# Will this change to a Trainium2 kernel pass its check?

The kernel runs 3 model parts in a row (unet, mamba780, pythia1b) on the 8 cores of one Trainium2 chip. It is written with Tile and Bass and kept as a source tree under src/, which a build step joins into one file. The check builds it, runs it in the instruction-level simulator with the race detector on, and compares the outputs with a reference. The source before the change passes.

## The change

~~~diff
--- a/src/mamba/layer.py
+++ b/src/mamba/layer.py
@@ -2,26 +2,21 @@
 from src.common.exchange import gather, scatter
 from src.mamba import prep, project, rows, setup, tail
 from src.mamba.config import CH, GROUP
-WORDS = mybir.dt.int32
 ROWS = "rows"
 def enter(k):
-    prep.run(k)
     setup.blank(k)
 def body(k):
     project.run(k)
 def share(k):
     a = k.arena
     tail.partial(k)
-    gather(k.tc, [(a["ma.pays"][:, :, :].bitcast(WORDS), a["ma.pay"][:, :].bitcast(WORDS), "R p n -> S p R n", None)])
+    words = mybir.dt.int32
+    gather(k.tc, [(a["ma.pays"][:, :, :].bitcast(words), a["ma.pay"][:, :].bitcast(words), "R p n -> S p R n", None)])
     prep.wrap(k)
-    def fill(s, part):
-        if not part:
-            rows.squares(k, s)
-        rows.partial(k, s, *((0, 9), (9, 12))[part])
-    tail.finish(k, fill)
+    tail.finish(k, lambda s: rows.partial(k, s, 0, 12))
 def exchange_rows(k):
-    part, parts = (k.arena[n][:, :, :].bitcast(WORDS) for n in ("ma.part", "ma.parts"))
-    scatter(k.tc, parts, part.rearrange("p s x -> p (s x)"), "R p (S x) -> S p R x", stream=ROWS)
+    a = k.arena
+    scatter(k.tc, a["ma.parts"][:, :, :], a["ma.part"][:, :, :, :].rearrange("p s i c -> p (s i c)"), "R p (S x) -> S p R x", stream=ROWS)
 def finish_rows(k, s):
     rows.finish(k, s, k.vpid)
 def last(k):
--- a/src/mamba/mix.py
+++ b/src/mamba/mix.py
@@ -1,6 +1,6 @@
 from concourse import mybir
 from src.common.pe import turn as turn_tiles
-from src.mamba.config import POS, SEG, TAIL
+from src.mamba.config import POS, SEG, VAL
 from src.mamba.plan import G_O
 ALU = mybir.AluOpType
 TURN, SUM = (2, 3), (6, 7, 2)
@@ -27,16 +27,20 @@
             out = a.bank[SUM[m]][64 * b : 64 * b + 64, 128 * i : POS]
             ins = T.matmul(out, lhsT=vd[:, i, 64 * head : 64 * head + 64], rhs=fade[:, head, SEG[i] : SEG[i + 1]], start=i == 0, stop=i == 2)
     s.sums.append(s.pe.up(ins))
-def gate(k, s, m, gated, tail):
+def gate(k, s, m, gated):
     nc, a = k.nc, k.arena
-    V, A, cols = nc.vector, nc.scalar, slice(POS - TAIL, POS) if tail else slice(0, POS)
-    uc, sg, col = (a["ma." + n] for n in ("uc", "sg", "col"))
-    y, y2, yg = (a[f"ma.{n}{'t' if tail else ''}"][:, m, :] for n in ("y", "y2", "yg"))
+    V, A = nc.vector, nc.scalar
+    uc, sg, y, y2, yg, col = (a["ma." + n] for n in ("uc", "sg", "y", "y2", "yg", "col"))
     s.pe.hold(V, s.sums[m])
-    s.dve.up(V.scalar_tensor_tensor(out=y2, in0=uc[:, m, cols], scalar=a["ma.skip"][:, m : m + 1], in1=a.bank[SUM[m]][:, cols], op0=ALU.mult, op1=ALU.add))
+    s.dve.up(V.scalar_tensor_tensor(out=y2[:, m, :], in0=uc[:, m, :], scalar=a["ma.skip"][:, m : m + 1], in1=a.bank[SUM[m]][:, 0:POS], op0=ALU.mult, op1=ALU.add))
     s.dve.chain(V)
     s.act.hold(V, gated[m])
-    s.dve.hold(A, s.dve.up(V.tensor_tensor(out=y, in0=y2, in1=sg[:, m, cols], op=ALU.mult)))
-    s.act.up(A.activation(out=y2, in_=y, func=mybir.ActivationFunctionType.Square))
-    s.act.up(A.activation(out=yg, in_=y, func=mybir.ActivationFunctionType.Copy, scale=col[:, G_O + m : G_O + m + 1]))
+    n = s.dve.up(V.tensor_tensor(out=y[:, m, :], in0=y2[:, m, :], in1=sg[:, m, :], op=ALU.mult))
+    s.dve.hold(A, n)
+    if m < VAL - 1:
+        s.act.up(A.activation(out=y2[:, m, :], in_=y[:, m, :], func=mybir.ActivationFunctionType.Square))
+    else:
+        s.dve.chain(V)
+        s.dve.up(V.tensor_tensor(out=y2[:, m, :], in0=y[:, m, :], in1=y[:, m, :], op=ALU.mult))
+    s.act.up(A.activation(out=yg[:, m, :], in_=y[:, m, :], func=mybir.ActivationFunctionType.Copy, scale=col[:, G_O + m : G_O + m + 1]))
 
--- a/src/mamba/plan.py
+++ b/src/mamba/plan.py
@@ -1,7 +1,6 @@
 from src.common.arena import BF16, F32
-from src.mamba.config import GROUP, IN, MINE, POS, TAIL, VAL
+from src.mamba.config import IN, MINE, POS, VAL
 ROWS = 35
-SQUARES = 3 * GROUP
 G_A, G_O, TAP = 0, 12, 15
 def tap(m, j):
     return TAP + 3 * j + m if m < VAL else TAP + 12 + 2 * j + m - VAL
@@ -21,12 +20,11 @@
         "u", at,
         ("ma.R3", [96, POS], BF16), ("ma.run", [6, POS], F32), ("ma.lo", [6, POS], BF16), ("ma.dtb", [128, 6], F32),
         ("ma.ss", [128, 3, 3], F32), ("ma.rs", [128, 3], F32), ("ma.dt", [128, 3, 6], F32), ("ma.dta", [128, 3, 6], F32), ("ma.d3", [128, 3, 18], BF16), ("ma.nrun", [128, 3, 6], F32),
-        ("ma.res", [128, 12, 24], BF16), ("ma.mid", [128, 12, 24], F32), ("ma.tot", [128, TAIL], F32), ("ma.rms", [128, 3], F32), ("xp", [128, 16, 24], BF16),
-        ("ma.pay", [128, 336], BF16), ("ma.pays", [128, 8, 336], BF16),
+        ("ma.res", [128, 12, 24], BF16), ("ma.mid", [128, 12, 24], F32), ("ma.tot", [128, 27], F32), ("xp", [128, 16, 24], BF16),
+        ("ma.pay", [128, 342], BF16), ("ma.pays", [128, 8, 342], BF16),
     )
-    a.pack("u", 32768, ("ma.part", [128, 8, SQUARES + 6], BF16), *((f"ma.y1s{i}", [128, 192], BF16) for i in range(3)))
-    a.pack("u", 32768, *((f"ma.{n}t", [128, VAL, TAIL], BF16) for n in ("y", "y2", "yg")))
+    a.pack("u", 32768, ("ma.part", [128, 8, 3, 192], BF16), *((f"ma.y1s{i}", [128, 192], BF16) for i in range(3)))
     a.pack("u", 32768, ("ma.half", [128, 4, 576], BF16), ("ma.total", [128, 576], F32))
-    a.pack("w2", 0, ("ma.parts", [128, 8, SQUARES + 6], BF16))
+    a.pack("w2", 0, ("ma.parts", [128, 8, 576], BF16))
     a.pack("u", 32768 + 2560 + 1536 + 1536 + 3072 + 4608 + 2048 + 1568, *((f"ma.y1.{i}", [128, 1536], BF16) for i in range(3)))
 
--- a/src/mamba/prep.py
+++ b/src/mamba/prep.py
@@ -7,71 +7,69 @@
 ACT = mybir.ActivationFunctionType
 RES, SCALE = 5, 6
 CUT = 768
-def run(k):
+def run(k, s):
     nc, a = k.nc, k.arena
     T, A, V = nc.tensor, nc.scalar, nc.vector
     y0, h, ss, rs, junk, col, res, ident = [a[f"y0.{i}"] for i in range(3)], *(a["ma." + n] for n in ("h", "ss", "rs", "junk", "col", "res")), a["ident"]
-    with k.sections.open("ma.prep") as s:
-        def squares(i):
-            s.act.chain(A)
-            s.act.up(A.activation(out=junk[:, 0:CUT], in_=y0[i][:, 0:CUT], func=ACT.Square, accum_out=ss[:, i, 0:1]))
-            s.act.chain(A)
-            s.act.up(A.activation(out=junk[:, 0:256], in_=y0[i][:, 0:256], func=ACT.Square, accum_out=ss[:, i, 1:2]))
-            x = y0[i][:, CUT:1280]
-            s.dve.chain(V)
-            s.dve.up(V.scalar_tensor_tensor(out=junk[:, CUT:1280], in0=x, scalar=1.0, in1=x, op0=ALU.mult, op1=ALU.mult, accum_out=ss[:, i, 2:3]))
-        for i in range(3):
-            for c in range(10):
-                at = 384 * (c % 2) + 128 * i
-                ins = T.transpose(out=a.half(c // 2)[:, at : at + 128], in_=y0[i][:, 128 * c : 128 * c + 128], identity=ident[:, :])
-            turned = s.pe.up(ins)
-            if i < 2:
-                squares(i)
+    def squares(i):
+        s.act.chain(A)
+        s.act.up(A.activation(out=junk[:, 0:CUT], in_=y0[i][:, 0:CUT], func=ACT.Square, accum_out=ss[:, i, 0:1]))
+        s.act.chain(A)
+        s.act.up(A.activation(out=junk[:, 0:256], in_=y0[i][:, 0:256], func=ACT.Square, accum_out=ss[:, i, 1:2]))
+        x = y0[i][:, CUT:1280]
+        s.dve.chain(V)
+        s.dve.up(V.scalar_tensor_tensor(out=junk[:, CUT:1280], in0=x, scalar=1.0, in1=x, op0=ALU.mult, op1=ALU.mult, accum_out=ss[:, i, 2:3]))
+    for i in range(3):
         for c in range(10):
-            ins = T.transpose(out=a.half(RES)[:, 32 * c : 32 * c + 32], in_=y0[2][96:128, 128 * c : 128 * c + 128], identity=ident[96:128, 96:128])
-        kept = s.pe.up(ins)
-        busy(k, s, 12)
-        squares(2)
-        s.pe.hold(A, turned)
-        s.pe.hold(V, turned)
-        def keep(b):
-            if b == 0:
-                s.dve.up(V.tensor_copy(out=h[:, 0:2, :], in_=a.half(0)[:, 0 : 2 * POS].rearrange("p (c t) -> p c t", t=POS)))
-            for c in (2 * b, 2 * b + 1) if b else ():
-                src, gain = a.half(b)[:, 384 * (c % 2) : 384 * (c % 2) + POS], col[:, G_A + c : G_A + c + 1]
-                if b < 4:
-                    s.dve.up(V.tensor_scalar(out=h[:, c, :], in0=src, scalar1=gain, scalar2=None, op0=ALU.mult))
-                else:
-                    s.act.up(A.activation(out=h[:, c, :], in_=src, func=ACT.Copy, scale=gain))
-        squared = s.act.n
-        keep(4)
-        keep(0)
-        keep(1)
-        s.act.hold(V, squared)
-        s.dve.chain(V)
-        s.dve.up(V.tensor_reduce(out=rs[:, :], in_=ss[:, :, :], axis=mybir.AxisListType.X, op=ALU.add))
-        s.dve.hold(nc.gpsimd)
-        rsqrt(k, s, rs[:, :], rs[:, :], EPS, 1.0 / CH)
-        s.pool.done(rs)
-        keep(2)
-        keep(3)
-        s.act.done(h, *a.bank[0:5])
-        s.dve.done(h, *a.bank[0:5])
-        s.pe.hold(V, kept)
-        tail = a.half(RES)[:, 0:320].rearrange("p (c t) -> p c t", t=32)
-        s.dve.up(V.tensor_copy(out=res[:, 0:10, :], in_=tail[:, :, 8:32]))
-        s.dve.up(V.tensor_copy(out=res[:, 10:12, :], in_=tail[:, 0:2, 8:32]))
-        s.dve.owns(res, junk, ss)
-        for c in (s.pe, s.act, s.dve):
-            c.owns(*y0)
-        s.pe.owns(*a.bank[0:6])
-        s.dve.owns(a.bank[RES])
-        s.pe.owns(ident)
-        s.act.owns(col, junk, ss)
-        s.dve.owns(col)
+            at = 384 * (c % 2) + 128 * i
+            ins = T.transpose(out=a.half(c // 2)[:, at : at + 128], in_=y0[i][:, 128 * c : 128 * c + 128], identity=ident[:, :])
+        turned = s.pe.up(ins)
+        if i < 2:
+            busy(k, s, 3)
+            squares(i)
+    for c in range(10):
+        ins = T.transpose(out=a.half(RES)[:, 32 * c : 32 * c + 32], in_=y0[2][96:128, 128 * c : 128 * c + 128], identity=ident[96:128, 96:128])
+    kept, ready = s.pe.up(ins), {}
+    busy(k, s, 2)
+    squares(2)
+    s.pe.hold(A, turned)
+    s.pe.hold(V, turned)
+    def keep(b):
+        if b == 0:
+            ready[0] = ready[1] = s.dve, s.dve.up(V.tensor_copy(out=h[:, 0:2, :], in_=a.half(0)[:, 0 : 2 * POS].rearrange("p (c t) -> p c t", t=POS)))
+        for c in (2 * b, 2 * b + 1) if b else ():
+            src, gain = a.half(b)[:, 384 * (c % 2) : 384 * (c % 2) + POS], col[:, G_A + c : G_A + c + 1]
+            if b < 4:
+                ready[c] = s.dve, s.dve.up(V.tensor_scalar(out=h[:, c, :], in0=src, scalar1=gain, scalar2=None, op0=ALU.mult))
+            else:
+                ready[c] = s.act, s.act.up(A.activation(out=h[:, c, :], in_=src, func=ACT.Copy, scale=gain))
+    squared = s.act.n
+    keep(4)
+    keep(0)
+    keep(1)
+    s.act.hold(V, squared)
+    s.dve.chain(V)
+    s.dve.up(V.tensor_reduce(out=rs[:, :], in_=ss[:, :, :], axis=mybir.AxisListType.X, op=ALU.add))
+    s.dve.hold(nc.gpsimd)
+    rsqrt(k, s, rs[:, :], rs[:, :], EPS, 1.0 / CH)
+    s.pool.owns(rs)
+    keep(2)
+    keep(3)
+    s.pe.hold(V, kept)
+    tail = a.half(RES)[:, 0:320].rearrange("p (c t) -> p c t", t=32)
+    s.dve.up(V.tensor_copy(out=res[:, 0:10, :], in_=tail[:, :, 8:32]))
+    s.dve.up(V.tensor_copy(out=res[:, 10:12, :], in_=tail[:, 0:2, 8:32]))
+    s.dve.owns(res, junk, ss)
+    for c in (s.pe, s.act, s.dve):
+        c.owns(*y0)
+    s.pe.owns(ident)
+    s.act.owns(col, junk, ss)
+    s.dve.owns(col)
+    return [ready[c] for c in range(OWN)]
 def scale(k, s):
     nc, a = k.nc, k.arena
     V, T, dg, rs = nc.vector, nc.tensor, a["ma.dg"], a["ma.rs"]
+    s.pool.hold(V)
     for i in range(3):
         n = s.dve.up(V.tensor_scalar(out=dg[:, i, :], in0=a["eye"][:, :], scalar1=rs[:, i : i + 1], scalar2=None, op0=ALU.mult))
     s.dve.hold(T, n)
--- a/src/mamba/project.py
+++ b/src/mamba/project.py
@@ -1,11 +1,11 @@
 from concourse import mybir
 from src.common.pe import group
 from src.common.tables import EXP, SILU, SOFTPLUS, preload
-from src.mamba import decay, mix, plan, prep, tail
+from src.mamba import decay, mix, plan, prep
 from src.mamba.config import GET, OWN, POS, PUT, TAPS, VAL
 ALU = mybir.AluOpType
 ACT = mybir.ActivationFunctionType
-PROJ = (0, 1)
+PROJ, FIRST = (0, 1), 7
 SLOT = {PUT: 1, GET: 2, 0: 0}
 def run(k):
     nc, a = k.nc, k.arena
@@ -13,12 +13,17 @@
     h, wu, wz, R, x, acc, uc, sg, link, fade, diag, up = (a["ma." + n] for n in ("h", "wu", "wz", "R", "x", "acc", "uc", "sg", "link", "fade", "diag", "up"))
     with k.sections.open("ma.project") as s:
         banks, freed, mixed, soft, spent = [], [], {}, {}, []
-        def matmuls(w, at):
+        def matmuls(w, at, tiles=None):
             n = len(banks)
-            bank = a.bank[PROJ[n % 2]]
+            bank = a.bank[PROJ[n % 2] if n else FIRST]
             if n >= 2:
                 s.dve.hold(T, freed[n - 2])
-            banks.append((bank[:, 0:POS], s.pe.up(group(T, bank[:, 0:POS], ((w[:, c, at : at + 128], h[:, c, :]) for c in range(OWN))))))
+            for c in range(OWN):
+                if tiles:
+                    line, count = tiles[c]
+                    line.hold(T, count)
+                ins = T.matmul(bank[:, 0:POS], lhsT=w[:, c, at : at + 128], rhs=h[:, c, :], start=c == 0, stop=c == OWN - 1)
+            banks.append((bank[:, 0:POS], s.pe.up(ins)))
         def scale(out):
             bank, n = banks[len(freed)]
             s.pe.hold(V, n)
@@ -65,9 +70,10 @@
             for head in (2 * m, 2 * m + 1):
                 decay.spread(k, s, head, ready, spent)
         gated, faded, zs, turned = {}, {}, [], {}
+        tiles = prep.run(k, s)
         preload(k, SOFTPLUS)
+        matmuls(wu, 128 * PUT, tiles)
         projected = decay.project(k, s)
-        matmuls(wu, 128 * PUT)
         keep = prep.scale(k, s)
         ready = decay.steps(k, s, projected)
         preload(k, EXP)
@@ -118,20 +124,12 @@
         for m in range(VAL):
             gates(m)
         mix.heads(k, s, 2, faded)
-        early = a.bank[tail.PART], a["ma.y2t"], a["ma.ygt"]
-        s.pe.done(early[0])
         for m in range(VAL):
-            mix.gate(k, s, m, gated, True)
-        s.dve.done(early[0])
-        s.act.done(*early)
-        for m in range(VAL):
-            mix.gate(k, s, m, gated, False)
+            mix.gate(k, s, m, gated)
         s.dve.owns(up)
         s.pe.owns(diag, up, a["ma.wdt"], a["ones"], a["ones32"], a["upto"], a["eye"], a["sel"], a["mask"], a["ident"])
         s.act.owns(col)
         s.dve.owns(a["ma.na"], a["ma.per"], a["ma.rs"], a["ma.skip"], a["eye"], R, x, link, col)
         s.act.owns(link)
-        s.all_own(acc, uc, sg, fade, *(a["ma." + n] for n in ("dt", "dta", "d3", "dg", "nrun", "R3", "run", "lo", "vd", "y", "y2", "yg")), *(b for n, b in enumerate(a.bank) if n != tail.PART))
-        s.dve.owns(a["ma.yt"])
-        s.act.owns(a["ma.yt"])
+        s.all_own(acc, uc, sg, fade, *(a["ma." + n] for n in ("dt", "dta", "d3", "dg", "nrun", "R3", "run", "lo", "vd", "y", "y2", "yg")), *a.bank)
 
--- a/src/mamba/rows.py
+++ b/src/mamba/rows.py
@@ -1,12 +1,9 @@
 import concourse.bass as bass
 from concourse import mybir
-from src.common.arena import F32
-from src.common.norm import rsqrt
 from src.common.pe import group
-from src.mamba.config import EPS, GROUP, INNER, VAL
-from src.mamba.plan import SQUARES
+from src.mamba.config import GROUP, VAL
 ALU = mybir.AluOpType
-BANKS, SQ = (1, 2, 5, 6), 7
+BANKS = (1, 2, 5, 6)
 RING = len(BANKS)
 def partial(k, s, first, last):
     nc, a = k.nc, k.arena
@@ -21,42 +18,27 @@
         terms = ((yg[:, m, 128 * i : 128 * i + 128], wo[:, m, 384 * n : 384 * n + 384]) for m in range(VAL))
         e, line, copy = (V, s.dve, V.tensor_copy) if at % 2 and at < 8 else (A, s.act, A.copy)
         s.pe.hold(e, s.pe.up(group(T, bank[:, 0:384], terms)))
-        freed.append((line, line.up(copy(out=part[:, 2 * n : 2 * n + 2, GROUP * i : GROUP * i + GROUP], in_=bank[:, 0:384].rearrange("p (s c) -> p s c", c=GROUP)))))
+        freed.append((line, line.up(copy(out=part[:, 2 * n : 2 * n + 2, i, :], in_=bank[:, 0:384].rearrange("p (s c) -> p s c", c=GROUP)))))
         line.owns(bank)
         s.pe.owns(bank)
     s.pe.done(yg, wo)
     for line in (s.act, s.dve):
         line.done(part)
-def squares(k, s):
-    a, V, acc = k.arena, k.nc.vector, k.arena.bank[SQ]
-    for i in range(3):
-        ins = group(k.nc.tensor, acc[:, i : i + 1], ((a["ma.y2"][:, m, 128 * i : 128 * i + 128], a["ones"][:, 0:1]) for m in range(VAL)))
-    s.pe.hold(V, s.pe.up(ins))
-    out = a["ma.part"][:, :, :].bitcast(F32)[:, :, SQUARES // 2 : SQUARES // 2 + 3]
-    s.dve.up(V.tensor_copy(out=out, in_=acc[:, 0:3].unsqueeze(1).to_broadcast([128, 8, 3])))
-    s.pe.owns(a["ma.y2"], a["ones"], acc)
-    s.dve.owns(acc)
 def finish(k, s, pid):
     nc, a = k.nc, k.arena
-    V, rms, parts, half, total = nc.vector, a["ma.rms"], a["ma.parts"], a["ma.half"], a["ma.total"]
+    V, tot, parts, half, total = nc.vector, a["ma.tot"], a["ma.parts"], a["ma.half"], a["ma.total"]
     up = s.dve.up
-    sums = parts[:, :, :].bitcast(F32)[:, :, SQUARES // 2 : SQUARES // 2 + 3].rearrange("p r c -> p c r")
-    up(V.tensor_reduce(out=rms[:, :], in_=sums, axis=mybir.AxisListType.X, op=ALU.add))
-    s.dve.hold(nc.gpsimd)
-    rsqrt(k, s, rms[:, :], rms[:, :], EPS, 1.0 / INNER)
-    up(V.tensor_tensor(out=half[:, :, :], in0=parts[:, 0:4, 0:SQUARES], in1=parts[:, 4:8, 0:SQUARES], op=ALU.add))
+    up(V.tensor_tensor(out=half[:, :, :], in0=parts[:, 0:4, :], in1=parts[:, 4:8, :], op=ALU.add))
     s.dve.chain(V)
     up(V.tensor_tensor(out=half[:, 0:2, :], in0=half[:, 0:2, :], in1=half[:, 2:4, :], op=ALU.add))
     s.dve.chain(V)
     up(V.tensor_tensor(out=total[:, :], in0=half[:, 0, :], in1=half[:, 1, :], op=ALU.add))
     s.dve.chain(V)
-    s.pool.hold(V)
     for i in range(3):
         y0 = a[f"y0.{i}"]
         up(V.scalar_tensor_tensor(
-            out=a[f"ma.y1s{i}"][:, :], in0=total[:, GROUP * i : GROUP * i + GROUP], scalar=rms[:, i : i + 1], in1=y0[:, bass.ds(pid * GROUP, GROUP)], op0=ALU.mult, op1=ALU.add))
+            out=a[f"ma.y1s{i}"][:, :], in0=total[:, GROUP * i : GROUP * i + GROUP], scalar=tot[:, 24 + i : 25 + i], in1=y0[:, bass.ds(pid * GROUP, GROUP)], op0=ALU.mult, op1=ALU.add))
         s.dve.done(a[f"ma.y1s{i}"])
         s.dve.owns(y0)
-    s.dve.owns(rms, parts, half, total)
-    s.pool.owns(rms)
+    s.dve.owns(tot, parts, half, total)
 
--- a/src/mamba/tail.py
+++ b/src/mamba/tail.py
@@ -3,24 +3,27 @@
 from src.common.norm import rsqrt_act
 from src.common.pe import group
 from src.common.tables import LOGS, preload
-from src.mamba.config import INNER, TAIL, VAL
+from src.mamba.config import INNER, POS, TAIL, VAL
 ALU = mybir.AluOpType
 PART, SUM = 3, 4
 N = 12 * TAIL
+SQ = TAIL + 3
 def squares(pay):
-    return pay.bitcast(F32)[..., N // 2 : N // 2 + TAIL]
+    return pay.bitcast(F32)[..., N // 2 : N // 2 + SQ]
 def partial(k):
     nc, a = k.nc, k.arena
-    T, V, y2, yg, wo, ones, pay = nc.tensor, nc.vector, a["ma.y2t"], a["ma.ygt"], a["ma.wo"], a["ones"], a["ma.pay"]
-    bank = a.bank[PART]
+    T, V, y2, yg, wo, ones, pay = nc.tensor, nc.vector, a["ma.y2"], a["ma.yg"], a["ma.wo"], a["ones"], a["ma.pay"]
+    bank, last = a.bank[PART], slice(POS - TAIL, POS)
     with k.sections.open("ma.partial") as s:
         tiles = range(VAL)
-        group(T, bank[:, N : N + TAIL], ((ones[:, :], y2[:, m, :]) for m in tiles))
+        group(T, bank[:, N : N + TAIL], ((ones[:, :], y2[:, m, last]) for m in tiles))
+        for i in range(3):
+            group(T, bank[:, N + TAIL + i : N + TAIL + i + 1], ((y2[:, m, 128 * i : 128 * i + 128], ones[:, 0:1]) for m in tiles))
         for n in range(12):
-            ins = group(T, bank[:, TAIL * n : TAIL * n + TAIL], ((wo[:, m, 128 * n : 128 * n + 128], yg[:, m, :]) for m in tiles))
+            ins = group(T, bank[:, TAIL * n : TAIL * n + TAIL], ((wo[:, m, 128 * n : 128 * n + 128], yg[:, m, last]) for m in tiles))
         s.pe.hold(V, s.pe.up(ins))
         s.dve.up(V.tensor_copy(out=pay[:, 0:N], in_=bank[:, 0:N]))
-        s.dve.up(V.tensor_copy(out=squares(pay[:, :]), in_=bank[:, N : N + TAIL]))
+        s.dve.up(V.tensor_copy(out=squares(pay[:, :]), in_=bank[:, N : N + SQ]))
         s.dve.done(pay)
         s.pe.owns(y2, yg, wo, ones)
         s.all_own(bank)
@@ -30,14 +33,13 @@
     bank = a.bank[SUM]
     with k.sections.open("ma.finish") as s:
         preload(k, LOGS)
-        fill(s, 0)
+        fill(s)
         s.pe.up(group(T, bank[:, 0:N], ((a["ident"][:, :], pays[:, r, 0:N]) for r in range(8))))
         s.dve.up(V.tensor_reduce(out=tot[:, :], in_=squares(pays[:, :, :]).rearrange("p r c -> p c r"), axis=mybir.AxisListType.X, op=ALU.add))
         s.dve.hold(nc.scalar)
         rsqrt_act(k, s, tot[:, :], tot[:, :], 1.0 / INNER)
         s.act.hold(V)
         s.pe.hold(V)
-        fill(s, 1)
         sums = bank[:, 0:N].rearrange("p (n t) -> p n t", t=TAIL)
         scale = tot[:, 0:TAIL].unsqueeze(1).to_broadcast([128, 12, TAIL])
         mid = a["ma.mid"]
--- a/src/pythia/plan.py
+++ b/src/pythia/plan.py
@@ -29,6 +29,6 @@
         ("py.pT", [128, B], BF16), ("py.dg", [B, B], BF16), ("py.t", small, F32), ("py.mix", small, BF16), ("py.pre", [128, UP, B], F32), ("py.hid", [128, UP, B], BF16),
         ("py.xb", [128, IN, B], F32), *((f"py.part{h}", [128, IN // 2 * B], BF16) for h in (0, 1)), ("py.y", [128, IN, B], BF16),
     )
-    a.pack("u", 43232, *((f"py.all{h}", [128, 8, IN // 2 * B], BF16) for h in (0, 1)))
+    a.pack("u", 43136, *((f"py.all{h}", [128, 8, IN // 2 * B], BF16) for h in (0, 1)))
     a.pack("kv", 0, ("py.rowsout", [B, 2048], BF16))
 
~~~

## Review

The diff moves prep.run out of its own section into ma.project and changes sizes in src/mamba/plan.py such as ma.pay (336 to 342). The first question: where does src/mamba/plan.py place its tiles in u, w2 and elsewhere, so that overlaps among ma.tot, ma.pays, ma.part, and ma.y1 can be computed?

~~~text
$ cat -n src/mamba/plan.py | sed -n '1,35p'
1	from src.common.arena import BF16, F32
2	from src.mamba.config import GROUP, IN, MINE, POS, TAIL, VAL
3	ROWS = 35
4	SQUARES = 3 * GROUP
5	G_A, G_O, TAP = 0, 12, 15
6	def tap(m, j):
7	    return TAP + 3 * j + m if m < VAL else TAP + 12 + 2 * j + m - VAL
8	def weights(a):
9	    a.pack("w1", 0, ("ma.wu", [128, IN, MINE + 256], BF16), ("ma.wz", [128, IN, MINE], BF16), ("ma.h", [128, IN, POS], BF16))
10	    a.pack("w2", 0, ("ma.wdt", [128, IN, 6], BF16), ("ma.wo", [128, VAL, 1536], BF16))
11	    a.pack(
12	        "vec", 2560,
13	        ("ma.rows", [ROWS, 128], BF16), ("ma.col", [128, ROWS], F32), ("ma.head", [1, 18], BF16), ("ma.per", [128, 18], F32), ("ma.skip", [128, 3], F32), ("ma.na", [128, 6], F32),
14	    )
15	def place(a):
16	    at = a.pack("u", 32768, ("ma.junk", [128, 1280], BF16), ("ma.dg", [128, 3, 128], F32), ("ma.R", [128, POS], F32), ("ma.x", [128, 2, POS], F32))
17	    at = a.pack("u", at, ("ma.acc", [128, VAL, POS], F32), ("ma.diag", [128, 8, 128], BF16), ("ma.up", [128, 2, POS + 4], BF16))
18	    at = a.pack("u", at, ("ma.uc", [128, VAL + 2, POS], BF16), ("ma.sg", [128, VAL, POS], BF16), ("ma.vd", [128, 3, MINE], BF16), ("ma.link", [128, 768], BF16))
19	    at = a.pack("u", at, ("ma.fade", [128, 6, 768], BF16), ("ma.y", [128, VAL, POS], BF16), ("ma.y2", [128, VAL, POS], BF16), ("ma.yg", [128, VAL, POS], BF16))
20	    a.pack(
21	        "u", at,
22	        ("ma.R3", [96, POS], BF16), ("ma.run", [6, POS], F32), ("ma.lo", [6, POS], BF16), ("ma.dtb", [128, 6], F32),
23	        ("ma.ss", [128, 3, 3], F32), ("ma.rs", [128, 3], F32), ("ma.dt", [128, 3, 6], F32), ("ma.dta", [128, 3, 6], F32), ("ma.d3", [128, 3, 18], BF16), ("ma.nrun", [128, 3, 6], F32),
24	        ("ma.res", [128, 12, 24], BF16), ("ma.mid", [128, 12, 24], F32), ("ma.tot", [128, TAIL], F32), ("ma.rms", [128, 3], F32), ("xp", [128, 16, 24], BF16),
25	        ("ma.pay", [128, 336], BF16), ("ma.pays", [128, 8, 336], BF16),
26	    )
27	    a.pack("u", 32768, ("ma.part", [128, 8, SQUARES + 6], BF16), *((f"ma.y1s{i}", [128, 192], BF16) for i in range(3)))
28	    a.pack("u", 32768, *((f"ma.{n}t", [128, VAL, TAIL], BF16) for n in ("y", "y2", "yg")))
29	    a.pack("u", 32768, ("ma.half", [128, 4, 576], BF16), ("ma.total", [128, 576], F32))
30	    a.pack("w2", 0, ("ma.parts", [128, 8, SQUARES + 6], BF16))
31	    a.pack("u", 32768 + 2560 + 1536 + 1536 + 3072 + 4608 + 2048 + 1568, *((f"ma.y1.{i}", [128, 1536], BF16) for i in range(3)))
~~~

The plan lines give the declaration order of the u tiles, though the start of later tenants of u is not shown. The diff makes matmuls start in bank 7, with prep's read of half bank 5 now in the same section. Which banks and tiles do decay.project, which project.py calls next, and decay.steps write, and what do they wait for?

~~~text
$ cat -n src/mamba/decay.py | sed -n '1,80p'
1	from concourse import mybir
2	from src.common.pe import group
3	from src.common.pe import turn as turn_tiles
4	from src.mamba.config import OWN, POS, SEG
5	ALU = mybir.AluOpType
6	ACT = mybir.ActivationFunctionType
7	DT, COL, ROW = 2, 3, 2
8	PAIRS = ((4, 5), (6, 7))
9	def project(k, s):
10	    a, T = k.arena, k.nc.tensor
11	    for i in range(3):
12	        ins = group(T, a.bank[DT][:, 6 * i : 6 * i + 6], ((a["ma.h"][:, c, 128 * i : 128 * i + 128], a["ma.wdt"][:, c, :]) for c in range(OWN)))
13	    return s.pe.up(ins)
14	def steps(k, s, projected):
15	    nc, a = k.nc, k.arena
16	    V, dt, dta = nc.vector, a["ma.dt"], a["ma.dta"]
17	    bank, flat = a.bank[DT], dt[:, :, :].rearrange("p i h -> p (i h)")
18	    s.pe.hold(V, projected)
19	    for i in range(3):
20	        s.dve.up(V.scalar_tensor_tensor(out=dt[:, i, :], in0=bank[:, 6 * i : 6 * i + 6], scalar=a["ma.rs"][:, i : i + 1], in1=a["ma.per"][:, 12:18], op0=ALU.mult, op1=ALU.add))
21	    s.dve.hold(nc.scalar)
22	    s.act.hold(V, s.act.up(nc.scalar.activation(out=flat, in_=flat, func=ACT.Softplus)))
23	    rate, d3 = a["ma.na"][:, :].unsqueeze(1).to_broadcast([128, 3, 6]), a["ma.d3"]
24	    s.dve.up(V.tensor_tensor(out=dta[:, :, :], in0=dt[:, :, :], in1=rate, op=ALU.mult))
25	    s.dve.chain(V)
26	    for term in range(3):
27	        ready = s.dve.up(V.tensor_copy(out=d3[:, :, 6 * term : 6 * term + 6], in_=dta[:, :, :]))
28	        s.dve.chain(V)
29	        if term < 2:
30	            s.dve.up(V.tensor_tensor(out=dta[:, :, :], in0=dta[:, :, :], in1=d3[:, :, 6 * term : 6 * term + 6], op=ALU.subtract))
31	            s.dve.chain(V)
32	    return ready
33	def sums(k, s, ready):
34	    nc, a = k.nc, k.arena
35	    T, V, d3, upto, nrun, col = nc.tensor, nc.vector, a["ma.d3"], a["upto"], a["ma.nrun"], a.bank[COL]
36	    s.dve.hold(T, ready)
37	    for i in range(3):
38	        terms = ((upto if r == i else a["ones"], d3[:, r, 6 * term : 6 * term + 6]) for r in range(i + 1) for term in range(3))
39	        ins = group(T, col[:, 6 * i : 6 * i + 6], ((lhs[:, :], rhs) for lhs, rhs in terms))
40	    s.pe.hold(V, s.pe.up(ins))
41	    return s.dve.up(V.tensor_scalar_mul(nrun[:, :, :].rearrange("p i h -> p (i h)"), col[:, 0:18], -1.0))
42	def turn(k, s, ready):
43	    nc, a = k.nc, k.arena
44	    T, V, R3, row = nc.tensor, nc.vector, a["ma.R3"], a.bank[ROW]
45	    s.dve.hold(T, ready)
46	    n = s.pe.up(turn_tiles(T, row, (a["ma.nrun"][:, i, :] for i in range(3)), a["eye"][:, :]))
47	    rest, lo, minus = a["ma.run"], a["ma.lo"], row[0:6, 0:POS]
48	    def split():
49	        s.pe.hold(V, n)
50	        s.dve.up(V.tensor_scalar_mul(R3[0:6, :], minus, -1.0))
51	        s.dve.chain(V)
52	        s.dve.up(V.scalar_tensor_tensor(out=rest[:, :], in0=minus, scalar=-1.0, in1=R3[0:6, :], op0=ALU.mult, op1=ALU.subtract))
53	        s.dve.chain(V)
54	        s.dve.up(V.tensor_copy(out=lo[:, :], in_=rest[:, :]))
55	        s.dve.chain(V)
56	        s.dve.up(V.tensor_copy(out=R3[32:38, :], in_=lo[:, :]))
57	        return s.dve.up(V.tensor_tensor(out=R3[64:70, :], in0=rest[:, :], in1=lo[:, :], op=ALU.subtract))
58	    return split
59	def spread(k, s, h, ready, spent):
60	    nc, a = k.nc, k.arena
61	    T, A, R3, sel = nc.tensor, nc.scalar, a["ma.R3"], a["sel"]
62	    s.dve.hold(T, ready)
63	    if h >= 2:
64	        s.act.hold(T, spent[h - 2])
65	    banks = [a.bank[b] for b in PAIRS[h % 2]]
66	    marks = []
67	    for i in range(3):
68	        n, out = POS - 128 * i, banks[0][:, 0:POS] if i == 0 else banks[1][:, 256 * (i - 1) : 256 * (i - 1) + POS - 128 * i]
69	        T.matmul(out, lhsT=sel[:, h, :], rhs=R3[:, 128 * i : POS], start=True, stop=False)
70	        ins = T.matmul(out[:, 0:128], lhsT=a["ident"][:, :], rhs=a["mask"][:, :], start=False, stop=True)
71	        if i != 1:
72	            marks.append(s.pe.up(ins))
73	    for i in range(3):
74	        s.pe.hold(A, marks[min(i, 1)])
75	        src = banks[0][:, 0:POS] if i == 0 else banks[1][:, 256 * (i - 1) : 256 * (i - 1) + POS - 128 * i]
76	        n = s.act.up(A.activation(out=a["ma.fade"][:, h, SEG[i] : SEG[i + 1]], in_=src, func=ACT.Exp, bias=a["ma.nrun"][:, i, h : h + 1], scale=1.0))
77	    spent.append(n)
~~~

The plan lines showed the tiles but no chain semantics. The diff also puts prep.run after the definitions in ma.project. What does the rest of project.py do with banks, s.dve and s.pe counts, and who reads h?

~~~text
$ cat -n src/mamba/project.py | sed -n '9,88p'
9	SLOT = {PUT: 1, GET: 2, 0: 0}
10	def run(k):
11	    nc, a = k.nc, k.arena
12	    T, A, V, col = nc.tensor, nc.scalar, nc.vector, a["ma.col"]
13	    h, wu, wz, R, x, acc, uc, sg, link, fade, diag, up = (a["ma." + n] for n in ("h", "wu", "wz", "R", "x", "acc", "uc", "sg", "link", "fade", "diag", "up"))
14	    with k.sections.open("ma.project") as s:
15	        banks, freed, mixed, soft, spent = [], [], {}, {}, []
16	        def matmuls(w, at):
17	            n = len(banks)
18	            bank = a.bank[PROJ[n % 2]]
19	            if n >= 2:
20	                s.dve.hold(T, freed[n - 2])
21	            banks.append((bank[:, 0:POS], s.pe.up(group(T, bank[:, 0:POS], ((w[:, c, at : at + 128], h[:, c, :]) for c in range(OWN))))))
22	        def scale(out):
23	            bank, n = banks[len(freed)]
24	            s.pe.hold(V, n)
25	            freed.append(s.dve.up(V.tensor_tensor(out=out, in0=bank, in1=R[:, :], op=ALU.mult)))
26	        def convolve(m, scaled=False):
27	            u, out, tap = x[:, len(mixed) % 2, :], acc[:, SLOT[m], :], lambda j: col[:, plan.tap(m, j) : plan.tap(m, j) + 1]
28	            if not scaled:
29	                s.dve.hold(V, list(mixed.values())[-2])
30	                scale(u)
31	            s.dve.hold(V, freed[len(mixed)])
32	            s.dve.up(V.tensor_scalar(out=out, in0=u, scalar1=tap(3), scalar2=None, op0=ALU.mult))
33	            for back in (1, 2, 3):
34	                s.dve.chain(V)
35	                mixed[m] = s.dve.up(V.scalar_tensor_tensor(out=out[:, back:], in0=u[:, 0 : POS - back], scalar=tap(3 - back), in1=out[:, back:], op0=ALU.mult, op1=ALU.add))
36	        def convolve_pe(m, bank):
37	            s.dve.hold(T, freed[2 + m])
38	            at = TAPS * (m - 1)
39	            turned[m] = bank[:, 0:POS], s.pe.up(group(T, bank[:, 0:POS], ((diag[:, at + j, :], up[:, m - 1, j : j + POS]) for j in range(TAPS))))
40	        def soften(m):
41	            if m in turned:
42	                src, n = turned[m]
43	                s.pe.hold(A, n)
44	            else:
45	                src = acc[:, SLOT[m], :]
46	                s.dve.hold(A, mixed[m])
47	            soft[m] = s.act.up(A.activation(out=uc[:, m, :], in_=src, func=ACT.Silu))
48	        def gates(m):
49	            s.dve.hold(A, zs[m])
50	            gated[m] = s.act.up(A.activation(out=sg[:, m, :], in_=sg[:, m, :], func=ACT.Silu))
51	        def links():
52	            s.act.hold(T, soft[GET])
53	            b0, b1 = a.bank[4], a.bank[5]
54	            s.act.hold(T, spent[-1])
55	            for i, out in enumerate((b0[:, 0:POS], b1[:, 0:256], b1[:, 256:384])):
56	                ins = T.matmul(out, lhsT=uc[:, PUT, 128 * i : 128 * i + 128], rhs=uc[:, GET, 128 * i : POS], start=True, stop=True)
57	            s.pe.hold(A, s.pe.up(ins))
58	            s.act.up(A.copy(out=link[:, 0:384], in_=b0[:, 0:384]))
59	            s.act.up(A.copy(out=link[:, 384:768], in_=b1[:, 0:384]))
60	            return s.act.n
61	        def fades(m):
62	            for head in (2 * m, 2 * m + 1):
63	                faded[head] = s.dve.up(V.tensor_tensor(out=fade[:, head, :], in0=fade[:, head, :], in1=link[:, :], op=ALU.mult))
64	        def spread(m):
65	            for head in (2 * m, 2 * m + 1):
66	                decay.spread(k, s, head, ready, spent)
67	        gated, faded, zs, turned = {}, {}, [], {}
68	        preload(k, SOFTPLUS)
69	        projected = decay.project(k, s)
70	        matmuls(wu, 128 * PUT)
71	        keep = prep.scale(k, s)
72	        ready = decay.steps(k, s, projected)
73	        preload(k, EXP)
74	        split = decay.turn(k, s, decay.sums(k, s, ready))
75	        matmuls(wu, 128 * GET)
76	        keep()
77	        scale(x[:, 0, :])
78	        ready = split()
79	        convolve(PUT, True)
80	        scale(x[:, 1, :])
81	        matmuls(wu, 0)
82	        spread(0)
83	        convolve(GET, True)
84	        matmuls(wu, 128)
85	        spread(1)
86	        convolve(0)
87	        matmuls(wu, 256)
88	        s.pe.done(wu)
~~~

The diff uses hold, up, chain, done, owns and all_own, and the section s. Where are these methods defined, and where are busy, a.half and pack defined?

~~~text
$ grep -rnE 'def (hold|up|chain|done|owns|all_own|busy|half|pack|gather|scatter|rsqrt|open|preload|group|rsqrt_act)\b' src
src/pythia/load.py:22:def up(k, ins):
src/common/norm.py:4:def rsqrt(k, s, out, src, eps, scale=None):
src/common/norm.py:13:def rsqrt_act(k, s, out, src, scale):
src/common/warm.py:4:def busy(k, s, count, bank=7):
src/common/arena.py:32:    def pack(self, zone, start, *rows):
src/common/arena.py:42:    def half(self, i):
src/common/stream.py:21:    def group(self, name, rows, queue=None):
src/common/tables.py:3:def preload(k, name):
src/common/order.py:9:    def up(self, ins, by=1):
src/common/order.py:13:    def hold(self, engine, n=None):
src/common/order.py:17:    def owns(self, *tensors):
src/common/order.py:19:    def done(self, *tensors):
src/common/order.py:21:    def chain(self, engine):
src/common/order.py:29:    def all_own(self, *tensors):
src/common/order.py:38:    def open(self, name):
src/common/exchange.py:6:def gather(tc, *parts, stream=None, many=False):
src/common/exchange.py:19:def scatter(tc, dst, src, pattern, stream=None):
src/common/pe.py:1:def group(T, out, terms, first=True, last=True):
~~~

The decay and project lines show that spread head 1 writes banks 6 and 7 after a DVE hold on the split count, and decay.project adds no own hold before bank 2. The grep placed hold, up, chain, done, owns and all_own in src/common/order.py. What do they do about counts, and what does open do at the start and end of a section?

~~~text
$ cat -n src/common/order.py | sed -n '1,60p'
1	from contextlib import contextmanager
2	SETS = 6
3	LINES = ("pe", "act", "dve", "pool", "aux")
4	def views(tensors):
5	    return [t[:] for t in {t.name: t for t in tensors}.values()]
6	class Count:
7	    def __init__(self, tc, name):
8	        self.sem, self.n, self.tensors, self.early = tc.alloc_semaphore(name), 0, [], {}
9	    def up(self, ins, by=1):
10	        ins.then_inc(self.sem, by)
11	        self.n += by
12	        return self.n
13	    def hold(self, engine, n=None):
14	        n = self.n if n is None else n
15	        if n > 0:
16	            engine.wait_ge(self.sem, n)
17	    def owns(self, *tensors):
18	        self.tensors += tensors
19	    def done(self, *tensors):
20	        self.early.setdefault(self.n, []).extend(tensors)
21	    def chain(self, engine):
22	        self.hold(engine)
23	class Section:
24	    def __init__(self, counts):
25	        for c in counts:
26	            c.n, c.tensors, c.early = 0, [], {}
27	        self.pe, self.act, self.dve, self.pool, self.aux = counts
28	        self.rows, self.values, self.sums = [], [], []
29	    def all_own(self, *tensors):
30	        for c in (self.pe, self.act, self.dve, self.pool, self.aux):
31	            if c.n:
32	                c.owns(*tensors)
33	class Sections:
34	    def __init__(self, tc):
35	        self.tc, self.turn = tc, 0
36	        self.sets = [[Count(tc, f"{line}{i}") for line in LINES] for i in range(SETS)]
37	    @contextmanager
38	    def open(self, name):
39	        counts = self.sets[self.turn % SETS]
40	        self.turn += 1
41	        done, s, nc = {}, Section(counts), self.tc.nc
42	        with self.tc.tile_critical(name=name, done=done):
43	            yield s
44	            for c, engine in zip(counts, (nc.tensor, nc.scalar, nc.vector, nc.gpsimd)):
45	                if c.n in c.early and c.tensors:
46	                    c.hold(engine)
47	                    c.up(engine.nop())
48	            for c in counts:
49	                for n, tensors in sorted({**c.early, **({c.n: c.early.get(c.n, []) + c.tensors} if c.n else {})}.items()):
50	                    done[(c.sem, n)] = views(tensors)
~~~

Nothing seen so far shows how prep.scale and its keep end, or how rsqrt joins the pool line. The diff replaces pool.done by pool.owns and adds a pool hold. Which bank does prep.scale write, and who waits for the gpsimd result?

~~~text
$ cat -n src/mamba/prep.py | sed -n '55,120p'
55	        s.pool.done(rs)
56	        keep(2)
57	        keep(3)
58	        s.act.done(h, *a.bank[0:5])
59	        s.dve.done(h, *a.bank[0:5])
60	        s.pe.hold(V, kept)
61	        tail = a.half(RES)[:, 0:320].rearrange("p (c t) -> p c t", t=32)
62	        s.dve.up(V.tensor_copy(out=res[:, 0:10, :], in_=tail[:, :, 8:32]))
63	        s.dve.up(V.tensor_copy(out=res[:, 10:12, :], in_=tail[:, 0:2, 8:32]))
64	        s.dve.owns(res, junk, ss)
65	        for c in (s.pe, s.act, s.dve):
66	            c.owns(*y0)
67	        s.pe.owns(*a.bank[0:6])
68	        s.dve.owns(a.bank[RES])
69	        s.pe.owns(ident)
70	        s.act.owns(col, junk, ss)
71	        s.dve.owns(col)
72	def scale(k, s):
73	    nc, a = k.nc, k.arena
74	    V, T, dg, rs = nc.vector, nc.tensor, a["ma.dg"], a["ma.rs"]
75	    for i in range(3):
76	        n = s.dve.up(V.tensor_scalar(out=dg[:, i, :], in0=a["eye"][:, :], scalar1=rs[:, i : i + 1], scalar2=None, op0=ALU.mult))
77	    s.dve.hold(T, n)
78	    for i in range(3):
79	        ins = T.matmul(a.bank[SCALE][:, 128 * i : 128 * i + 128], lhsT=a["ones32"][:, :], rhs=dg[:, i, :], start=True, stop=True)
80	    n = s.pe.up(ins)
81	    def evacuate():
82	        s.pe.hold(V, n)
83	        s.dve.up(V.tensor_copy(out=a["ma.R"][:, :], in_=a.bank[SCALE][:, 0:POS]))
84	        s.dve.chain(V)
85	    return evacuate
86	def wrap(k):
87	    with k.sections.open("ma.wrap") as s:
88	        for i in range(3):
89	            y0 = k.arena[f"y0.{i}"]
90	            s.pool.up(k.nc.gpsimd.tensor_copy(out=y0[:, 1280:1536], in_=y0[:, 0:256]))
91	            s.pool.owns(y0)
~~~

The plan lines did not show which Pythia tiles use u after 43136. The diff moves py.all there and widens ma.pays. Which pack calls place tiles in the zones u, w2 and kv, and where is the zone size given?

~~~text
$ grep -rnE '\.pack\(|"(u|w1|w2|kv|vec)", *[0-9a-z]|def (half|pack|busy|rsqrt|rsqrt_act)|zones?\b' src
src/mamba/plan.py:9:    a.pack("w1", 0, ("ma.wu", [128, IN, MINE + 256], BF16), ("ma.wz", [128, IN, MINE], BF16), ("ma.h", [128, IN, POS], BF16))
src/mamba/plan.py:10:    a.pack("w2", 0, ("ma.wdt", [128, IN, 6], BF16), ("ma.wo", [128, VAL, 1536], BF16))
src/mamba/plan.py:11:    a.pack(
src/mamba/plan.py:12:        "vec", 2560,
src/mamba/plan.py:16:    at = a.pack("u", 32768, ("ma.junk", [128, 1280], BF16), ("ma.dg", [128, 3, 128], F32), ("ma.R", [128, POS], F32), ("ma.x", [128, 2, POS], F32))
src/mamba/plan.py:17:    at = a.pack("u", at, ("ma.acc", [128, VAL, POS], F32), ("ma.diag", [128, 8, 128], BF16), ("ma.up", [128, 2, POS + 4], BF16))
src/mamba/plan.py:18:    at = a.pack("u", at, ("ma.uc", [128, VAL + 2, POS], BF16), ("ma.sg", [128, VAL, POS], BF16), ("ma.vd", [128, 3, MINE], BF16), ("ma.link", [128, 768], BF16))
src/mamba/plan.py:19:    at = a.pack("u", at, ("ma.fade", [128, 6, 768], BF16), ("ma.y", [128, VAL, POS], BF16), ("ma.y2", [128, VAL, POS], BF16), ("ma.yg", [128, VAL, POS], BF16))
src/mamba/plan.py:20:    a.pack(
src/mamba/plan.py:21:        "u", at,
src/mamba/plan.py:27:    a.pack("u", 32768, ("ma.part", [128, 8, SQUARES + 6], BF16), *((f"ma.y1s{i}", [128, 192], BF16) for i in range(3)))
src/mamba/plan.py:28:    a.pack("u", 32768, *((f"ma.{n}t", [128, VAL, TAIL], BF16) for n in ("y", "y2", "yg")))
src/mamba/plan.py:29:    a.pack("u", 32768, ("ma.half", [128, 4, 576], BF16), ("ma.total", [128, 576], F32))
src/mamba/plan.py:30:    a.pack("w2", 0, ("ma.parts", [128, 8, SQUARES + 6], BF16))
src/mamba/plan.py:31:    a.pack("u", 32768 + 2560 + 1536 + 1536 + 3072 + 4608 + 2048 + 1568, *((f"ma.y1.{i}", [128, 1536], BF16) for i in range(3)))
src/pythia/plan.py:13:    a.pack("w3", 0, *((f"py.{n}", [128, IN, HEAD], BF16) for n in ("wq", "wk", "wv")), ("py.wo", [128, PART, 2048], BF16))
src/pythia/plan.py:14:    a.pack("kv", 0, ("py.keys", [128, PART, B, PAST], BF16), ("py.v", [128, B, HEAD], BF16))
src/pythia/plan.py:15:    a.pack("w3", 0, *((f"py.raw{i}", [128, B // 2, HEAD], BF16) for i in (0, 1)))
src/pythia/plan.py:16:    a.pack("u", 0, ("py.wup", [128, IN, 1024], BF16))
src/pythia/plan.py:17:    a.pack("w1", 0, *((f"py.wdown{i}", [128, DOWN[i + 1] - DOWN[i], 2048], BF16) for i in range(3)))
src/pythia/plan.py:18:    a.pack(
src/pythia/plan.py:19:        "vec", 3200,
src/pythia/plan.py:24:    a.pack(
src/pythia/plan.py:25:        "u", 59456,
src/pythia/plan.py:32:    a.pack("u", 43232, *((f"py.all{h}", [128, 8, IN // 2 * B], BF16) for h in (0, 1)))
src/pythia/plan.py:33:    a.pack("kv", 0, ("py.rowsout", [B, 2048], BF16))
src/common/norm.py:4:def rsqrt(k, s, out, src, eps, scale=None):
src/common/norm.py:13:def rsqrt_act(k, s, out, src, scale):
src/common/warm.py:4:def busy(k, s, count, bank=7):
src/common/kit.py:14:        self.arena.pack("const", 0, *consts.PLACES)
src/common/arena.py:9:    ("vec", 4608),
src/common/arena.py:11:    ("w1", 33792),
src/common/arena.py:12:    ("w2", 9376),
src/common/arena.py:14:    ("kv", 24576),
src/common/arena.py:15:    ("u", 88448),
src/common/arena.py:32:    def pack(self, zone, start, *rows):
src/common/arena.py:33:        first, room = ZONES[zone]
src/common/arena.py:38:            assert start <= room, f"{name} ends at {start} of {room} bytes in zone {zone}"
src/common/arena.py:42:    def half(self, i):
src/unet/plan.py:4:    a.pack(
(53 lines in all)
~~~

The zone u has 88448 bytes and w2 has 9376; Count and Section show that each section clears its counts and that done maps a count to tensors. The diff empties enter of prep.run. In which order does the schedule call enter, body, share and exchange_rows, and what lies between them?

~~~text
$ cat -n src/schedule.py | sed -n '25,104p'
25	    a, behind = k.arena, k.stream.behind
26	    place(a)
27	    unet_load.first(k, ins)
28	    consts.build(k)
29	    unet_setup.pads(k)
30	    pythia_setup.blank(k)
31	    unet_load.vectors(k, ins)
32	    consts.scan(k)
33	    consts.select(k)
34	    unet.enter(k)
35	    behind(a["un.ab0"])
36	    unet_load.conv(k, ins, "un.w2", "unet_w_c2")
37	    pythia_load.keys(k, ins, 0)
38	    unet_load.columns(k, ins)
39	    warm(k, "warm1", 10)
40	    unet.conv1(k)
41	    pythia_setup.turn_keys(k, 0)
42	    behind(a["un.ab1"])
43	    unet_load.attention(k, ins)
44	    unet_load.output(k, ins)
45	    mamba_load.vectors(k, ins)
46	    pythia_load.vectors(k, ins)
47	    unet_setup.columns(k)
48	    warm(k, "warm2", 14, 4)
49	    unet.conv2(k)
50	    unet_setup.cut(k)
51	    warm(k, "warm3", 30, 4)
52	    behind(a["un.ab0"])
53	    mamba_load.steps(k, ins)
54	    mamba_load.inputs(k, ins)
55	    mamba_load.outputs(k, ins)
56	    pythia_load.keys(k, ins, 1)
57	    unet.attention(k)
58	    mamba_setup.vectors(k, 5)
59	    mamba_setup.fold(k)
60	    pythia_setup.turn_keys(k, 1)
61	    pythia_setup.vectors(k, 3)
62	    unet.finish(k)
63	    warm(k, "warm5", 10, 4)
64	    behind(a["un.y0s2"])
65	    pythia_load.attention(k, ins, ("w_q", "w_k", "w_v"))
66	    pythia_load.up(k, ins)
67	    pythia_load.cache(k, ins)
68	    mamba.enter(k)
69	    mamba.body(k)
70	    pythia_load.down(k, ins, 0)
71	    mamba.share(k)
72	    pythia_setup.receive(k)
73	    behind(a["ma.pay"])
74	    pythia_load.attention(k, ins, ("w_o",))
75	    pythia_load.down(k, ins, 1)
76	    pythia_load.down(k, ins, 2)
77	    pythia.enter(k, lambda s, part: busy(k, s, (3, 8)[part]))
78	    mamba.exchange_rows(k)
79	    tc.no_sync_barrier()
80	    unet.store(k, outs)
81	    pythia.project(k)
82	    pythia.attention(k, lambda s: mamba.finish_rows(k, s))
83	    pythia.outputs(k)
84	    collect(tc, unet.last(k), *pythia.last(k), *mamba.last(k))
85	    warm(k, "warm6", 10)
86	    sync = k.nc.sync
87	    sync.clobber_nop([sync.lower_ap(a[n][tuple(slice(None) for _ in a[n].shape)]) for n in pythia_plan.SPENT])
88	    unet.store_last(k, outs)
89	    mamba.store(k, outs)
90	    pythia.store(k, outs)
~~~

The prep lines show scale writing bank 6 after its own DVE hold and the diff shows the scatter now handing BF16 views instead of int32 ones. What do gather and scatter require of the dtype and shapes?

~~~text
$ cat -n src/common/exchange.py | sed -n '1,60p'
1	from concourse import mybir
2	from concourse.replica_groups import get_cc_xor_peer_info
3	CORES = 8
4	GROUPS = [list(range(8))]
5	ARRIVALS = 16
6	def gather(tc, *parts, stream=None, many=False):
7	    sends = [send for part in parts for send in part]
8	    with tc.collective(replica_groups=GROUPS, shared_outs=[send[0] for send in sends], sems=len(parts) + many, stream=stream) as cc:
9	        own = cc.sems[-1] if many else None
10	        counts = [
11	            sum(cc.remote_dma_broadcast_einops(dst, src, remote_sem=sem, repeat=pattern, sizes=sizes, local_sem=own) for dst, src, pattern, sizes in part)
12	            for sem, part in zip(cc.sems, parts)
13	        ]
14	        for sem, n, part in zip(cc.sems, counts, parts):
15	            assert n == ARRIVALS * len(part)
16	            cc.wait_inc(sem, n, acquire=[send[0] for send in part])
17	        if many:
18	            cc.wait_inc(own, len(sends) * tc.nc.gpsimd.remote_dma_broadcast_local_sem_inc, acquire_for_writing=[send[1] for send in sends], block_collective=True)
19	def scatter(tc, dst, src, pattern, stream=None):
20	    with tc.collective(replica_groups=GROUPS, shared_outs=[dst], sems=1, stream=stream) as cc:
21	        n = cc.remote_dma_broadcast_einops(dst, src, remote_sem=cc.sems[0], rearrange=pattern)
22	        cc.wait_inc(cc.sems[0], n, acquire=[dst])
23	def collect(tc, *parts):
24	    with tc.collective(replica_groups=GROUPS, shared_outs=[p[0] for p in parts], sems=len(parts), stream="to core 0", alternate_barrier_sems=True) as cc:
25	        for arm in tc.SwitchCoreId([mybir.EngineType.Pool], n=128):
26	            rank = arm.logical % CORES
27	            if not rank:
28	                cc.wait_entry_barrier(synchronizes=[])
29	            for sem, (buffer, source, place) in zip(cc.sems, parts):
30	                if rank:
31	                    to = get_cc_xor_peer_info(arm.logical, rank)
32	                    cc.remote_dma(place(rank), source, remote_sem=sem, pid=to.peer_pid, routing_id=to.peer_routing_id, dma_engine_mask=to.peer_dma_mask)
33	                else:
34	                    arrivals = sum(get_cc_xor_peer_info(arm.logical, r).peer_dma_mask.bit_count() for r in range(1, CORES))
35	                    cc.wait_inc(sem, arrivals, acquire=[buffer])
~~~

The diff holds the PE on each h chunk and runs busy between transposes, and rsqrt runs on gpsimd. What do the bodies in src/common/norm.py, warm.py and arena.py and the setup code contain?

~~~text
$ grep -rnE . src/common/norm.py
1:from concourse import mybir
2:ALU = mybir.AluOpType
3:ACT = mybir.ActivationFunctionType
4:def rsqrt(k, s, out, src, eps, scale=None):
5:    P = k.nc.gpsimd
6:    n, w = out.shape[0], out.free_size()
7:    first, op = (0.0, ALU.max) if scale is None else (scale, ALU.mult)
8:    s.pool.up(P.tensor_scalar(out=out, in0=src, scalar1=first, scalar2=eps, op0=op, op1=ALU.add))
9:    s.pool.chain(P)
10:    power = k.arena["power"]
11:    s.pool.owns(power)
12:    return s.pool.up(P.tensor_tensor(out=out, in0=out, in1=power[0:n, 0:w], op=ALU.pow))
13:def rsqrt_act(k, s, out, src, scale):
14:    A, eps = k.nc.scalar, k.arena["eps5"]
15:    s.act.up(A.activation(out=out, in_=src, func=ACT.Ln, bias=eps[0 : out.shape[0], :], scale=scale))
16:    s.act.chain(A)
17:    s.act.owns(eps)
18:    return s.act.up(A.activation(out=out, in_=out, func=ACT.Exp, scale=-0.5))
~~~

Exchange takes dtype from the views and norm's rsqrt chains on pool, so neither lost a wait in those lines. rows.finish now reads ma.tot, written in ma.finish, inside pythia.attention; place packs ma.tot in u after the tiles listed before it. Which bytes do the Pythia tiles from 59456 cover, and do they lie over ma.tot or ma.pays?

~~~text
$ cat -n src/pythia/plan.py | sed -n '1,35p'
1	from src.common.arena import BF16, F32
2	from src.pythia.config import B, DOWN, HEAD, IN, PART, PAST, UP
3	VECTORS = (("g_a", IN), ("b_a", IN), ("g_m", IN), ("b_m", IN), ("b_o", IN), ("b_down", IN), ("b_up", UP), ("b_q", PART), ("b_k", PART), ("b_v", PART))
4	ROWS = sum(n for _, n in VECTORS)
5	SPENT = [f"py.{n}" for n in ("wk", "wv", "wup", "v", "wo", "wdown0", "wdown1", "wdown2", "mean", "c", "cm", "ha", "hm", "vn", "kq", "sT", "e", "p", "t", "mix", "pre", "hid")]
6	def at(name):
7	    first = 0
8	    for n, rows in VECTORS:
9	        if n == name:
10	            return first, first + rows
11	        first += rows
12	def weights(a):
13	    a.pack("w3", 0, *((f"py.{n}", [128, IN, HEAD], BF16) for n in ("wq", "wk", "wv")), ("py.wo", [128, PART, 2048], BF16))
14	    a.pack("kv", 0, ("py.keys", [128, PART, B, PAST], BF16), ("py.v", [128, B, HEAD], BF16))
15	    a.pack("w3", 0, *((f"py.raw{i}", [128, B // 2, HEAD], BF16) for i in (0, 1)))
16	    a.pack("u", 0, ("py.wup", [128, IN, 1024], BF16))
17	    a.pack("w1", 0, *((f"py.wdown{i}", [128, DOWN[i + 1] - DOWN[i], 2048], BF16) for i in range(3)))
18	    a.pack(
19	        "vec", 3200,
20	        ("py.rows", [ROWS, 128], BF16), ("py.col", [128, ROWS], F32), ("py.turn", [128, 2], BF16), ("py.bq", [128, PART], F32),
21	    )
22	def place(a):
23	    small = [128, PART, B]
24	    a.pack(
25	        "u", 59456,
26	        ("py.x2", [128, 12, B], BF16), ("py.mean", [128, B], F32), ("py.var", [128, B], F32), ("py.c", [128, IN, B], F32), ("py.cm", [128, IN, B], F32),
27	        ("py.ha", [128, IN, B], BF16), ("py.hm", [128, IN, B], BF16), ("py.q", small, BF16), ("py.k", small, BF16), ("py.vn", small, F32), ("py.kq", small, F32),
28	        ("py.sT", [128, B], F32), ("py.nm", [B, 1], F32), ("py.tot", [B, 1], F32), ("py.e", [B, PAST + 1], F32), ("py.p", [B, PAST + 1], BF16),
29	        ("py.pT", [128, B], BF16), ("py.dg", [B, B], BF16), ("py.t", small, F32), ("py.mix", small, BF16), ("py.pre", [128, UP, B], F32), ("py.hid", [128, UP, B], BF16),
30	        ("py.xb", [128, IN, B], F32), *((f"py.part{h}", [128, IN // 2 * B], BF16) for h in (0, 1)), ("py.y", [128, IN, B], BF16),
31	    )
32	    a.pack("u", 43232, *((f"py.all{h}", [128, 8, IN // 2 * B], BF16) for h in (0, 1)))
33	    a.pack("kv", 0, ("py.rowsout", [B, 2048], BF16))
~~~

With the field sizes implied by the printed lines the Pythia tiles likely end near 71040, below ma.tot, though B and PAST were not printed. One fewer Section shifts which of the six sets each later section takes at order.py line 39. What do the Tile pages say of clearing a critical section's semaphores and of its done map?

~~~text
$ grep -rnE 'tile_critical|sem(aphore)?s?[^.]{0,60}(clear|reuse|reset)|clear[^.]{0,40}sem' docs
(library or docs, not printed)
~~~

The Tile page 02-tile.md says that Tile puts no waits between the instructions of a section's body, and that the compile stops if a semaphore listed in done= is cleared. How a set is reused after six sections stays open here. The question left is how the check judges the whole change.

## Verdict

1. The change moves prep.run from its own section into ma.project, drops the separate tail copies, sends row square sums with ma.pay, and shrinks ma.part.
2. Before, section ownership ordered h and banks 0 to 5. Between the instructions of one section's body Tile adds no waits. Now the first matmuls hold PE on ready[c] per h chunk, and decay.project follows on PE.
3. Banks: the first projection uses bank 7; scale uses 6. The DVE copies from bank 5 precede split(), whose count spread holds (decay.py 62); that count also follows the bank 7 read at project.py 77. Banks 0 to 4 are covered by ready.
4. rs: rsqrt runs on pool, and prep.scale now makes DVE wait for the pool count. No count has increments from two engines.
5. gate: the DVE square for the last tile is chained, and the partial waits for all of y2.
6. Memory: ma.part ends at 32768+9216=41984, three 384-byte rows end at 43136, the new py.all start. w2 has 9376 bytes for 9216. ma.pays likely still fits in u (88448). Pythia tiles from 59456 likely end below ma.tot; B and PAST were not read.
7. Open: reuse of the six semaphore sets is shifted by one section; the rest of project.py, tail.py and warm.py was not read. Every section resets its counts alike, so this weighs most but likely holds.

Forecast: passes.

## The check

~~~text
tile_stack_unet_mamba780_pythia1b.py: 45 modules, 1948 lines
Relative error of output 0 in the simulator: 3.822e-03
Relative error of output 1 in the simulator: 5.812e-03
Relative error of output 2 in the simulator: 6.604e-03
1 passed
~~~

## What the pass rests on

The check printed 1 passed with three relative errors below 0.7 percent, so the changed kernel is correct in that run. The diff shows one PE wait per h chunk in matmuls. Does the kernel fail when that wait alone is absent, and by which detector?

In src/mamba/project.py, matmuls holds PE on the count that prep.keep recorded for each chunk of ma.h. prep.run is now inside the ma.project section, and Tile adds no waits between the instructions of its body, so this hold orders the DVE and ACT writes of h before the first projection's reads. decay.project follows it on PE and relies on it too. Without it PE can read h while the DVE and ACT copies have not been made, as they wait for the transposes counted in turned and the squares. The run should fail on ma.h.

~~~diff
--- a/src/mamba/project.py
+++ b/src/mamba/project.py
@@ -21,7 +21,6 @@
             for c in range(OWN):
                 if tiles:
                     line, count = tiles[c]
-                    line.hold(T, count)
                 ins = T.matmul(bank[:, 0:POS], lhsT=w[:, c, at : at + 128], rhs=h[:, c, :], start=c == 0, stop=c == OWN - 1)
             banks.append((bank[:, 0:POS], s.pe.up(ins)))
         def scale(out):
~~~

The build likely succeeds; the run likely stops with a RaceCondition between a PE matmul reading ma.h and an ACT or DVE write of it, or with an uninitialized read of ma.h in the same matmul.

~~~text
tile_stack_unet_mamba780_pythia1b.py: 45 modules, 1947 lines
E   concourse.bass_interp.WorkerRaceCondition: Worker process crashed during simulation: 1 (exit code 1), 2 (exit code 1), 3 (exit code 1), 4 (exit code 1), 5 (exit code 1), 6 (exit code 1), 7 (exit code 1), 8 (exit code 1)
E   Worker 1 raised bass_rust.RaceCondition: Single-core race (core 0)
E   READ(timed_kernel/ma_h_206) without proper synchronization with prior op WRITE(timed_kernel/ma_h_206) which is DVE instruction #194, but this READ is only synchronized with DVE instructions through #190.
E   Prior Instruction I-2029 : DVE TensorCopy wait:S[dve3]>=10 out=[dt.bfloat16@timed_kernel/ma_h_206_set:[[4608, 128], [1, 768]]] in=[dt.bfloat16@bank0_set:[[1024, 128], [1, 768]]]  update:S[dve0]++1 layer=timed_kernel
E   Current Instruction I-2047 :  PE Matmult wait:S[dve5]>=67 out=[dt.float32@bank7_set:[[512, 128], [1, 384]]] in=[dt.bfloat16@timed_kernel/ma_h_206_set:[[4608, 128], [1, 384]], dt.bfloat16@timed_kernel/ma_wu_204_set+384:[[7680, 128], [1, 128]]] start_tensor_calc=True stop_tensor_calc=False tile_size=(128, 128) tile_position=(0, 0)  layer=timed_kernel
E   Prior WRITE AP: PhysicalAccessPattern(ap=[[4608, 128], [1, 768]], offset=0, dtype=dt.bfloat16, dynamic_ap_info=None, memref='timed_kernel/ma_h_206', memsetref='timed_kernel/ma_h_206_set', shape_register=None, bass_ap=None)
E   Current READ AP: PhysicalAccessPattern(ap=[[4608, 128], [1, 384]], offset=0, dtype=dt.bfloat16, dynamic_ap_info=None, memref='timed_kernel/ma_h_206', memsetref='timed_kernel/ma_h_206_set', shape_register=None, bass_ap=None)
E   Shadow view of prior WRITE:1256
E   Shadow view of current READ:1259
E   Prior Instruction Traceback:
E     File "test_sim_stack_unet_mamba780_pythia1b.py", line 1161, in test_tile_stack_unet_mamba780_pythia1b
E       _rtest()
E     File "test_sim_stack_unet_mamba780_pythia1b.py", line 867, in test_tile_stack_unet_mamba780_pythia1b
E       _ret = tile_stack_unet_mamba780_pythia1b_kernel(tc, ins, outs)
E     File "src/main.py:16, in tile_stack_unet_mamba780_pythia1b_kernel
E       schedule__run(tc, ins, outs)
E     File "src/schedule.py:69, in schedule__run
E       mamba_layer__body(k)
E     File "src/mamba/layer.py:9, in mamba_layer__body
E       mamba_project__run(k)
E     File "src/mamba/project.py:72, in mamba_project__run
E       tiles = mamba_prep__run(k, s)
E     File "src/mamba/prep.py:48, in mamba_prep__run
E       keep(0)
E     File "src/mamba/prep.py:39, in keep
E       ready[0] = ready[1] = s.dve, s.dve.up(V.tensor_copy(out=h[:, 0:2, :], in_=a.half(0)[:, 0 : 2 * mamba_config__POS].rearrange("p (c t) -> p c t", t=mamba_config__POS)))
E   Current Instruction Traceback:
E     File "test_sim_stack_unet_mamba780_pythia1b.py", line 1161, in test_tile_stack_unet_mamba780_pythia1b
E       _rtest()
E     File "test_sim_stack_unet_mamba780_pythia1b.py", line 867, in test_tile_stack_unet_mamba780_pythia1b
E       _ret = tile_stack_unet_mamba780_pythia1b_kernel(tc, ins, outs)
E     File "src/main.py:16, in tile_stack_unet_mamba780_pythia1b_kernel
E       schedule__run(tc, ins, outs)
E     File "src/schedule.py:69, in schedule__run
E       mamba_layer__body(k)
E     File "src/mamba/layer.py:9, in mamba_layer__body
E       mamba_project__run(k)
E     File "src/mamba/project.py:74, in mamba_project__run
E       matmuls(wu, 128 * mamba_config__PUT, tiles)
E     File "src/mamba/project.py:24, in matmuls
E       ins = T.matmul(bank[:, 0:mamba_config__POS], lhsT=w[:, c, at : at + 128], rhs=h[:, c, :], start=c == 0, stop=c == mamba_config__OWN - 1)
E   caused by RuntimeError: in instruction I-2047: OpDebugInfo(OpDebugInfoData { op_name: None, tensorizer_id: None, filename: Some("tile_stack_unet_mamba780_pythia1b.py"), lineno: Some(569), bass_funcname: Some("mamba_project__run.<locals>.matmuls"), kernel_name: Some("test_tile_stack_unet_mamba780_pythia1b:timed_kernel"), 
E   (The other workers' errors are in this exception's `raised`, and on stderr.)
1 failed
~~~

## Why

The changed src/mamba/prep.py writes ma.h inside the ma.project section, and 02-tile.md says that Tile puts no waits between the instructions of a tile_critical body. In src/mamba/project.py, line.hold(T, count) makes PE wait for the DVE or ACT count recorded for each chunk before the matmul that reads it; decay.project follows on PE. The changed kernel passed. With that hold alone removed, worker 1 raised RaceCondition: PE matmul I-2047 read ma.h without synchronization with DVE TensorCopy I-2029, the write from keep(0). The runs do not isolate the ACT-written chunks, the banks, the pool hold on ma.rs, the u placements or the shifted semaphore sets. The two versions that passed ordered the writes of ma.h before PE's reads, by section ownership or by explicit holds; the one without the holds raced.

Read before the verdict: src/mamba/plan.py:1-35, src/mamba/decay.py:1-80, src/mamba/project.py:9-88, src/common/order.py:1-60, src/mamba/prep.py:55-120, src/schedule.py:25-104, src/common/exchange.py:1-60, src/pythia/plan.py:1-35.
